# Will this change to a Trainium2 kernel pass its check?

The kernel runs 3 model parts in a row (fastc, vitl, phimoe) on the 8 cores of one Trainium2 chip. It is written with Tile and Bass and kept as a source tree under src/, which a build step joins into one file. The check builds it, runs it in the instruction-level simulator with the race detector on, and compares the outputs with a reference. The source before the change passes.

## The change

~~~diff
--- a/src/common/attention.py
+++ b/src/common/attention.py
@@ -16,8 +16,9 @@
         self.t = {k: env.tile(f"{name}_{k}") for k in ("p", "low", "best", "inv")}
         self.bound, self.chunks = bound, 0
         self.wide = [sec.bank(b, 1024) for b in WIDE] if bound is None else []
-        scores, sums, line = (SCORES, (SUMS,), LINE) if bound is None else ((0, 1, 2, 3), (4, 5), 6)
-        self.scores, self.sum_banks, self.line = [sec.bank(b) for b in scores], [sec.bank(b) for b in sums], sec.bank(line)
+        sums, line = ((SUMS,), LINE) if bound is None else ((4, 5), 6)
+        self.scores = [sec.bank(b) for b in SCORES] if bound is None else [sec.bank(b, 1024) for b in WIDE]
+        self.sum_banks, self.line = [sec.bank(b) for b in sums], sec.bank(line)
         self.free = [None] * RING
         self.pieces = self.steps = 0
         self.clock = 0.0
@@ -52,34 +53,41 @@
         take = lambda: nc.scalar.activation(target, shape, ACT.Copy)
         return sec.add("scalar", 0.2 + n * P / 1200, take, rows, [head.q], self.clock, drains=self.line)
     def weighted(self, head, first, n, ready, write):
-        sec, nc, t = self.sec, self.env.nc, self.t
-        width, bank = head.v.shape[2], self.sum_banks[self.chunks % len(self.sum_banks)]
+        sec, nc, t, size = self.sec, self.env.nc, self.t, n * P
+        width, bank, bound = head.v.shape[2], self.sum_banks[self.chunks % len(self.sum_banks)], self.bound
         self.chunks += 1
-        bias = 0.0 if self.bound is None else self.bound.shift[:, head.index : head.index + 1]
-        shift = [] if self.bound is None else [self.bound.tile]
+        group = 1 if bound is None else 2
         sums = bank[:, : n * width].rearrange("p (a b) -> p a b", a=n)
-        last, base = None, self.clock + 0.5
-        for r in range(self.tiles):
-            b, p = self.steps % len(self.scores), self.steps % RING
+        weights = t["p"][:].rearrange("p (a g) f -> p a g f", g=group)
+        bias, shift = (0.0, []) if bound is None else (bound.shift[:, head.index : head.index + 1], [bound.tile])
+        last, base, cost = None, self.clock + 0.5, 0.15 + group * size / 1200
+        for step, r in enumerate(range(0, self.tiles, group)):
+            ps, p = self.scores[self.steps % len(self.scores)], self.steps % (RING // group)
             self.steps += 1
-            prio = base + r * (0.1 + n * P / 1200)
-            def scores(ps=self.scores[b], r=r):
-                q = head.span(head.q, first, n)
-                out = ps[:, : n * P] if len(q.shape) == 2 else ps[:, : n * P].rearrange("p (a b) -> p a b", a=n)
-                return nc.tensor.matmul(out, head.tile(head.k, r), q, start=True, stop=True)
-            made = sec.add("tensor", 0.01 + n * P / RATE, scores, [ready if self.bound is None else None, *head.after], [head.q, head.k], prio, fills=self.scores[b])
-            exp = lambda ps=self.scores[b], p=p: nc.scalar.activation(t["p"][:, p, : n * P], ps[:, : n * P], ACT.Exp, bias=bias, scale=self.scale)
-            weights = sec.add("scalar", 0.1 + n * P / 1200, exp, [made, self.free[p], ready], [t["p"], *shift], prio, drains=self.scores[b])
+            prio = base + step * cost
+            def scores(ps=ps, r=r):
+                for g in range(group):
+                    q, out = head.span(head.q, first, n), ps[:, 512 * g : 512 * g + size]
+                    out = out if len(q.shape) == 2 else out.rearrange("p (a b) -> p a b", a=n)
+                    made = nc.tensor.matmul(out, head.tile(head.k, r + g), q, start=True, stop=True)
+                return made
+            after = [ready if bound is None else None, *head.after]
+            made = sec.add("tensor", group * (0.01 + size / RATE), scores, after, [head.q, head.k], prio, fills=ps)
+            source = ps[:, : 512 * group].rearrange("p (g f) -> p g f", g=group)[:, :, :size]
+            exp = lambda p=p, source=source: nc.scalar.activation(weights[:, p, :, :size], source, ACT.Exp, bias=bias, scale=self.scale)
+            done = sec.add("scalar", cost, exp, [made, self.free[p], ready], [t["p"], *shift], prio, drains=ps)
             def mixes(r=r, p=p):
-                for i in range(n):
-                    w = t["p"][:, p, i * P : i * P + P]
-                    out = nc.tensor.matmul(sums[:, i, :], w, head.v[:, r, :], start=(r, i) == (0, 0), stop=(r, i) == (self.tiles - 1, n - 1))
-                return out
-            after = [weights, last, head.values]
-            last = self.free[p] = sec.add("tensor", 0.042 * n, mixes, after, [t["p"], head.v], prio + 2.0, **into(bank, r == 0))
+                for g in range(group):
+                    for i in range(n):
+                        w, ends = weights[:, p, g, i * P : i * P + P], (r + g, i)
+                        flags = {"start": ends == (0, 0), "stop": ends == (self.tiles - 1, n - 1)}
+                        made = nc.tensor.matmul(sums[:, i, :], w, head.v[:, r + g, :], **flags)
+                return made
+            after = [done, last, head.values]
+            last = self.free[p] = sec.add("tensor", 0.042 * n * group, mixes, after, [t["p"], head.v], prio + 2.0, **into(bank, r == 0))
         total, inv = sums[:, :, width - 1], t["inv"][:, self.chunks - 1, :]
-        if self.bound is not None:
-            self.clock += self.tiles * (0.1 + n * P / 1200)
+        if bound is not None:
+            self.clock = base + cost * self.tiles / group
             low = lambda src=total: nc.vector.tensor_scalar_max(inv[:, :n], src, 1e-36)
             last, total = sec.add("vector", 0.12, low, [last], [t["inv"]], base, drains=bank), inv[:, :n]
         invert = lambda: nc.vector.reciprocal(inv[:, :n], total)
--- a/src/common/bound.py
+++ b/src/common/bound.py
@@ -1,7 +1,7 @@
 import numpy as np
 from concourse import mybir
 from src.common.base import ALU, BF16, F32, P, X
-LIMIT, SLACK = 23.0, 1.01
+LIMIT, SLACK = 40.0, 1.01
 def plan(name, heads, tokens, stage):
     shapes = {"sq": ((2 * heads, tokens), BF16), "norm": ((5,), F32), "shift": ((2,), F32), "safe": ((2,), mybir.dt.int32)}
     return {f"{name}_{k}": (*shape, stage, stage) for k, shape in shapes.items()}
--- a/src/common/env.py
+++ b/src/common/env.py
@@ -8,6 +8,7 @@
     "minus_half": ((1,), F32, "start", "pout"),
     "mean512": ((P,), BF16, "start", "pout"),
     "zeros": ((512,), BF16, "start", "pout"),
+    "spot": ((1,), F32, "start", "pout"),
     "marker": ((1,), BF16, "start", "pout"),
 }
 class Env:
@@ -17,7 +18,8 @@
         self.semaphores = Semaphores(tc)
         self.stream = None
         nc = self.nc
-        self.zeros = arena.tile("zeros")
+        self.zeros, self.spot = arena.tile("zeros"), arena.tile("spot")
+        nc.vector.memset(self.spot[:], 0.0)
         nc.vector.memset(self.zeros[:], 0.0)
         self.ident, self.ident32, self.minus_half, self.mean = (arena.tile(n) for n in ("ident", "ident32", "minus_half", "mean512"))
         eye = nc.inline_tensor(np.eye(P, dtype=ml_dtypes.bfloat16), name="eye")
--- a/src/common/section.py
+++ b/src/common/section.py
@@ -27,6 +27,9 @@
     def idle(self, count, bank, width=512):
         for _ in range(count):
             self.zeros_task(self.bank(bank, width), -9)
+    def preload(self, func):
+        spot = self.env.spot
+        self.add("scalar", 1.3, lambda: self.env.nc.scalar.activation(spot[:1], spot[:1], func), [], [spot], -9)
     def zeros_task(self, bank, prio, at=0.0):
         self.add("tensor", ZEROS, lambda: self._zeros(bank), [], [self.env.zeros], prio, fills=bank, at=at)
     def _fill(self, order):
--- a/src/fastc/attention.py
+++ b/src/fastc/attention.py
@@ -14,7 +14,8 @@
     bounded = background is not None
     nc, sec = env.nc, env.section("fastc_attention" if bounded else "fastc_attention_again")
     if bounded:
-        sec.idle(18, 0)
+        sec.idle(30, 7)
+        sec.preload(ACT.Exp)
     rows, send = env.tile("mix_rows"), env.tile("mix_send")
     gaps = lambda x: x[: c.HEAD, : 8 * c.OWN].rearrange("p (r f) -> p r f", r=8)[:, :, c.A]
     flat = lambda x: x[: c.HEAD, 8 * c.OWN :].rearrange("p (r f) -> p r f", r=8)
--- a/src/schedule.py
+++ b/src/schedule.py
@@ -3,6 +3,7 @@
 from src.common.columns import Columns, plan
 from src.common.env import spread
 from src.common.exchange import exchange
+from src.common.base import ACT
 from src.common.norms import norm_tasks, scaled
 from src.fastc import attention as fa
 from src.fastc import config as fc
@@ -31,7 +32,7 @@
     late = [f"phimoe_{k}" for k in ("v_past", "q0", "q1", "kv", "o0")]
     move = lambda key, before: order.insert([k for k, _ in order].index(before), order.pop([k for k, _ in order].index(key)))
     move("phimoe_k_past", "vitl_up0")
-    for key in late:
+    for key in late[:3]:
         move(key, "vitl_down2")
     return order, late
 def start(env, cols):
@@ -70,6 +71,9 @@
 def tail(env, cols, got, edge, taps):
     sec, two, three = env.section("fastc_tail", warm=7), cols["f_two"], cols["f_three"]
     sec.idle(14, 7)
+    sec.preload(ACT.Silu)
+    vh.prepare(sec, env)
+    ph.prepare(sec, env, cols["p_cols"])
     t, n, x1, x2, x3, x4 = (norm_tiles(env), *(env.tile(k) for k in ("ln_n", "x1", "x2", "x3", "x4")))
     own = lambda k, size: env.tile(k)[:, :, :size]
     ends = fa.project_out(sec, env, two, got, x1, x2, (0, 1, 2, 3))
@@ -102,6 +106,7 @@
 def second_layer_rest(env, cols, got):
     sec, third, nc = env.section("vitl_up", warm=7), cols["v_cols"], env.nc
     sec.idle(8, 7)
+    sec.preload(ACT.Silu)
     x, base, last_bias, bias = (env.tile(k) for k in ("v_x", "v_base", "vitl_b_down", "mlp_bias"))
     ends = va.project_out(sec, env, got, (0, 1))
     ready = vm.norm(sec, env, third, x, ends, (2, 3))
@@ -109,8 +114,9 @@
     ready.append(sec.add("gpsimd", 0.1, lambda: nc.gpsimd.tensor_scalar_mul(bias[:], third("b_up"), vc.SLOPE), [], [bias, third.tile], -1))
     vm.up(sec, env, ready, (0, 1, 2, 3))
     sec.run()
-    env.stream.ahead("vitl_down7")
+    env.stream.ahead("phimoe_o0")
     sec = env.section("vitl_down")
+    sec.preload(ACT.Exp)
     vm.down(sec, env, (4, 5))
     sec.run()
     env.stream.ahead("phimoe_o1")
@@ -131,8 +137,6 @@
                 cols[name].turn(i)
             def background(sec):
                 conv.tap_weights(sec, env, cols["f_three"], taps)
-                vh.prepare(sec, env)
-                ph.prepare(sec, env, cols["p_cols"])
             fa.attend(env, q, k, v, values, background)
             bound.redo(env, "f_at", lambda: fa.attend(env, q, k, v, values))
             x.send()()
@@ -141,10 +145,10 @@
         n_all, n_mine = env.tile("n_all"), env.tile("n_mine")
         with exchange(env, ("repeat", [(n_all[:], n_mine[:], "R p f -> S p R f")])) as x:
             tail(env, cols, mix_all, env.tile("edge"), taps)
-            stream.ahead("vitl_up4")
+            stream.ahead("vitl_up7")
             x.send()()
         marker = mark(env, n_all)
-        stream.ahead("phimoe_o0", marker)
+        stream.ahead("phimoe_q1", marker)
         base = env.tile("v_base")
         for i in range(2):
             part = slice(512 * i, 512 * i + 512)
--- a/src/vitl/attention.py
+++ b/src/vitl/attention.py
@@ -1,6 +1,6 @@
 from src.common.attention import Attention, Head
 from src.common.bound import Bound
-from src.common.base import ALU, P
+from src.common.base import ACT, ALU, P
 from src.vitl import config as c
 from src.vitl import heads
 CHUNKS = [(0, 2), (2, 3), (5, 3)]
@@ -9,7 +9,8 @@
 def attend(env, n, bounded):
     nc, sec = env.nc, env.section("vitl_attention" if bounded else "vitl_attention_again")
     if bounded:
-        sec.idle(32, 0)
+        sec.idle(34, 7)
+        sec.preload(ACT.Exp)
     rows, send, bias = env.tile("v_rows"), env.tile("vmix_send"), env.tile("b_folded")
     made = heads.project(sec, env, n, (4, 5, 6, 7), -2.0)
     bound = None
~~~

## Review

The diff adds preload and the "spot" tile in src/common/section.py and src/common/env.py, and moves work through sec.add with drains and fills. This look starts at the preload hunk: how does a section order its tasks, fill and drain banks, and lower them to instructions?

~~~text
$ cat -n src/common/section.py | sed -n '1,80p'
1	ZEROS = 0.22
2	LATENCY = 0.07
3	ENGINES = ("tensor", "scalar", "vector", "gpsimd")
4	class Task:
5	    def __init__(self, engine, cost, emit, after, uses, prio, at=0.0):
6	        self.engine, self.cost, self.emit, self.uses, self.prio, self.at = engine, cost, emit, uses, prio, at
7	        self.after = [t for t in after if t is not None]
8	        self.end = self.count = None
9	class Semaphores:
10	    def __init__(self, tc):
11	        self.sets = [{e: tc.alloc_semaphore(f"{e}_tasks{i}") for e in ENGINES} for i in range(2)]
12	        self.turn = 0
13	    def next(self):
14	        self.turn += 1
15	        return self.sets[self.turn % 2]
16	class Section:
17	    def __init__(self, env, name, warm=None):
18	        self.env, self.name, self.tasks, self.banks, self.users = env, name, [], {}, {}
19	        self.warm = None if warm is None else self.bank(warm)
20	    def bank(self, first, width=512):
21	        if first not in self.banks:
22	            self.banks[first] = self.env.bank(first, [width])
23	        return self.banks[first]
24	    def _zeros(self, bank=None):
25	        zeros, out = self.env.zeros, self.warm if bank is None else bank
26	        return self.env.nc.tensor.matmul(out[:, :512], zeros[:, :128], zeros[:], start=True, stop=True)
27	    def idle(self, count, bank, width=512):
28	        for _ in range(count):
29	            self.zeros_task(self.bank(bank, width), -9)
30	    def zeros_task(self, bank, prio, at=0.0):
31	        self.add("tensor", ZEROS, lambda: self._zeros(bank), [], [self.env.zeros], prio, fills=bank, at=at)
32	    def _fill(self, order):
33	        out, end = [], None
34	        for t in order:
35	            if t.engine == "tensor":
36	                start = t.end - t.cost
37	                gap = start - end if end is not None else 0.0
38	                if gap > 2 * ZEROS:
39	                    for _ in range(min(int((gap - ZEROS) / ZEROS), 16)):
40	                        out.append(Task("tensor", ZEROS, self._zeros, (), [self.warm, self.env.zeros], 0))
41	                end = t.end
42	            out.append(t)
43	        return out
44	    def add(self, engine, cost, emit, after=(), uses=(), prio=None, fills=None, drains=None, at=0.0):
45	        bank = fills if fills is not None else drains
46	        if bank is not None:
47	            users, uses = self.users.setdefault(id(bank), []), [*uses, bank]
48	            if fills is not None:
49	                after, users[:] = [*after, *users], []
50	        task = Task(engine, cost, emit, after, uses, len(self.tasks) if prio is None else prio, at)
51	        if bank is not None:
52	            users.append(task)
53	        self.tasks.append(task)
54	        return task
55	    def order(self):
56	        left = {e: [t for t in self.tasks if t.engine == e] for e in ENGINES}
57	        free, out = dict.fromkeys(ENGINES, 0.0), []
58	        while any(left.values()):
59	            best = None
60	            for e, tasks in left.items():
61	                ready = [(max([free[e], t.at] + [d.end + (0 if d.engine == e == "tensor" else LATENCY) for d in t.after]), t.prio, i) for i, t in enumerate(tasks) if all(d.end is not None for d in t.after)]
62	                if ready:
63	                    start = min(r[0] for r in ready)
64	                    _, prio, i = min((r for r in ready if r[0] <= max(start, free[e]) + 1e-9), key=lambda r: r[1])
65	                    if best is None or (start, prio) < best[:2]:
66	                        best = (start, prio, e, i)
67	            assert best, f"{self.name}: tasks wait for each other"
68	            start, _, e, i = best
69	            t = left[e].pop(i)
70	            t.end = free[e] = start + t.cost
71	            out.append(t)
72	        self.length = max(t.end for t in out)
73	        busy = {e: sum(t.cost for t in out if t.engine == e) for e in ENGINES}
74	        print(f"[section {self.name}] {self.length:.1f} us", {e: round(b, 1) for e, b in busy.items()}, len(out))
75	        return out
76	    def run(self):
77	        order = self.order()
78	        order = order if self.warm is None else self._fill(order)
79	        sems, counts, done = self.env.semaphores.next(), dict.fromkeys(ENGINES, 0), {}
80	        for t in order:
~~~

Lines 44 to 54 show that a fill waits for the bank's earlier users and a drain waits for none by itself; lines 20 to 23 key a bank on its first number, so width is fixed by the first caller. The lowering begins at line 76. How does run turn the order into semaphore waits, and what do uses reserve, for spot and the wide banks of the diff?

~~~text
$ cat -n src/common/section.py | sed -n '76,125p'
76	    def run(self):
77	        order = self.order()
78	        order = order if self.warm is None else self._fill(order)
79	        sems, counts, done = self.env.semaphores.next(), dict.fromkeys(ENGINES, 0), {}
80	        for t in order:
81	            counts[t.engine] += 1
82	            t.count = counts[t.engine]
83	            for tile in t.uses:
84	                done.setdefault(id(tile), (tile, {}))[1][t.engine] = t.count
85	        keys = {(sems[e], n): [] for e, n in counts.items() if n}
86	        for tile, last in done.values():
87	            for e, n in last.items():
88	                keys.setdefault((sems[e], n), []).append(tile)
89	        engine = lambda e: getattr(self.env.nc, e)
90	        with self.env.tc.tile_critical(name=self.name, done=keys):
91	            seen = {e: dict.fromkeys(ENGINES, 0) for e in ENGINES}
92	            for t in order:
93	                need = {}
94	                if t.engine == "gpsimd" and t.count > 1:
95	                    need["gpsimd"] = t.count - 1
96	                for d in t.after:
97	                    if d.engine != "tensor" or t.engine != "tensor":
98	                        need[d.engine] = max(need.get(d.engine, 0), d.count)
99	                for e, n in need.items():
100	                    if seen[t.engine][e] < n:
101	                        engine(t.engine).wait_ge(sems[e], n)
102	                        seen[t.engine][e] = n
103	                t.emit().then_inc(sems[t.engine], 1)
~~~

The section code read so far leaves open how the attention class places its banks; the diff changes self.scores, the ring index and the clock there. What are WIDE, SCORES, SUMS, LINE and RING, and which shape does the tile p have before the change?

~~~text
$ cat -n src/common/attention.py | sed -n '1,80p'
1	from src.common.norms import into
2	from src.common.base import ACT, ALU, BF16, F32, P, X
3	RING = 6
4	RATE = 1900.0
5	WIDE, SCORES, SUMS, LINE = (0, 2), (4, 5), 6, 7
6	def plan(name, stage):
7	    shapes = {"p": ((RING, 512), BF16), "low": ((8, 4), BF16), "best": ((8, 4, 2), F32), "inv": ((8, 4), F32)}
8	    return {f"{name}_{k}": (*shape, stage, stage) for k, shape in shapes.items()}
9	class Head:
10	    def __init__(self, q, k, v, row, tile, span, pieces, after=(), index=0):
11	        self.q, self.k, self.v, self.row, self.tile, self.span, self.pieces, self.after, self.index = q, k, v, row, tile, span, pieces, list(after), index
12	        self.values = None
13	class Attention:
14	    def __init__(self, sec, env, name, tiles, scale, bound=None):
15	        self.sec, self.env, self.tiles, self.scale = sec, env, tiles, scale
16	        self.t = {k: env.tile(f"{name}_{k}") for k in ("p", "low", "best", "inv")}
17	        self.bound, self.chunks = bound, 0
18	        self.wide = [sec.bank(b, 1024) for b in WIDE] if bound is None else []
19	        scores, sums, line = (SCORES, (SUMS,), LINE) if bound is None else ((0, 1, 2, 3), (4, 5), 6)
20	        self.scores, self.sum_banks, self.line = [sec.bank(b) for b in scores], [sec.bank(b) for b in sums], sec.bank(line)
21	        self.free = [None] * RING
22	        self.pieces = self.steps = 0
23	        self.clock = 0.0
24	    def largest(self, head, first, n, chunk):
25	        if self.bound is not None:
26	            return self.bound.made
27	        sec, nc, t, rows = self.sec, self.env.nc, self.t, []
28	        for i in range(n):
29	            best, low = t["best"][:, chunk, i, :], t["low"][:, chunk, i : i + 1]
30	            found = []
31	            for piece, parts in enumerate(head.pieces):
32	                b = self.pieces % 2
33	                self.pieces += 1
34	                width = max(place + cols.shape[-1] if len(cols.shape) == 2 else place + cols.shape[1] * cols.shape[2] for cols, place in parts)
35	                cost = 0.16 + width / 960
36	                def products(parts=parts, ps=self.wide[b], i=i):
37	                    for cols, place in parts:
38	                        size = cols.shape[1] if len(cols.shape) == 2 else cols.shape[1] * cols.shape[2]
39	                        out = nc.tensor.matmul(ps[:, place : place + size], head.tile(head.q, first + i), cols, start=True, stop=True)
40	                    return out
41	                made = sec.add("tensor", 0.01 + width / RATE, products, head.after, [head.q, head.k], self.clock, fills=self.wide[b])
42	                self.clock += cost
43	                reduce = lambda ps=self.wide[b], w=width, piece=piece, best=best: nc.vector.reduce_max(best[:, piece : piece + 1], ps[:, :w], X)
44	                found.append(sec.add("vector", cost, reduce, [made], [t["best"]], self.clock, drains=self.wide[b]))
45	            end = lambda low=low, best=best: nc.vector.tensor_reduce(low, best[:, : len(head.pieces)], X, ALU.max, negate=True)
46	            done = sec.add("vector", 0.08, end, found, [t["best"], t["low"]], self.clock)
47	            turn = lambda low=low, i=i: nc.tensor.matmul(self.line[head.row : head.row + 1, i * P : i * P + P], low, self.env.ident[:], start=True, stop=True)
48	            rows.append(sec.add("tensor", 0.08, turn, [done, *rows[-1:]], [t["low"], self.env.ident], self.clock + 0.3, **into(self.line, i == 0)))
49	        line = self.line[head.row : head.row + 1, : n * P]
50	        target = head.span(head.q, first, n)[head.row : head.row + 1]
51	        shape = line if len(target.shape) == 2 else line.rearrange("p (a b) -> p a b", a=n)
52	        take = lambda: nc.scalar.activation(target, shape, ACT.Copy)
53	        return sec.add("scalar", 0.2 + n * P / 1200, take, rows, [head.q], self.clock, drains=self.line)
54	    def weighted(self, head, first, n, ready, write):
55	        sec, nc, t = self.sec, self.env.nc, self.t
56	        width, bank = head.v.shape[2], self.sum_banks[self.chunks % len(self.sum_banks)]
57	        self.chunks += 1
58	        bias = 0.0 if self.bound is None else self.bound.shift[:, head.index : head.index + 1]
59	        shift = [] if self.bound is None else [self.bound.tile]
60	        sums = bank[:, : n * width].rearrange("p (a b) -> p a b", a=n)
61	        last, base = None, self.clock + 0.5
62	        for r in range(self.tiles):
63	            b, p = self.steps % len(self.scores), self.steps % RING
64	            self.steps += 1
65	            prio = base + r * (0.1 + n * P / 1200)
66	            def scores(ps=self.scores[b], r=r):
67	                q = head.span(head.q, first, n)
68	                out = ps[:, : n * P] if len(q.shape) == 2 else ps[:, : n * P].rearrange("p (a b) -> p a b", a=n)
69	                return nc.tensor.matmul(out, head.tile(head.k, r), q, start=True, stop=True)
70	            made = sec.add("tensor", 0.01 + n * P / RATE, scores, [ready if self.bound is None else None, *head.after], [head.q, head.k], prio, fills=self.scores[b])
71	            exp = lambda ps=self.scores[b], p=p: nc.scalar.activation(t["p"][:, p, : n * P], ps[:, : n * P], ACT.Exp, bias=bias, scale=self.scale)
72	            weights = sec.add("scalar", 0.1 + n * P / 1200, exp, [made, self.free[p], ready], [t["p"], *shift], prio, drains=self.scores[b])
73	            def mixes(r=r, p=p):
74	                for i in range(n):
75	                    w = t["p"][:, p, i * P : i * P + P]
76	                    out = nc.tensor.matmul(sums[:, i, :], w, head.v[:, r, :], start=(r, i) == (0, 0), stop=(r, i) == (self.tiles - 1, n - 1))
77	                return out
78	            after = [weights, last, head.values]
79	            last = self.free[p] = sec.add("tensor", 0.042 * n, mixes, after, [t["p"], head.v], prio + 2.0, **into(bank, r == 0))
80	        total, inv = sums[:, :, width - 1], t["inv"][:, self.chunks - 1, :]
~~~

WIDE is banks 0 and 2 at 1024, and a bounded attention takes sums 4 and 5 and line 6; p has RING 6 rows. Done lists per engine the last count for each used tile. The wide bounded scores now depend on who asks for a bank first and with what width. Which places in src/ request banks, idle banks, build an Attention or call prepare?

~~~text
$ grep -rnE '\.bank\(|\.idle\(|Attention\(|prepare\(|tap_weights|preload|env\.section\(|Bound\(' src
src/vitl/mlp.py:17:        ps, part = sec.bank(banks[i]).bitcast(BF16), slice(512 * i, 512 * i + 512)
src/vitl/mlp.py:24:        turned = sec.add("tensor", 0.35, turn, [made], [n, env.ident], fills=sec.bank(banks[i]))
src/vitl/mlp.py:31:            out.append(sec.add("scalar" if i else "vector", 0.35 if i else 0.25, take, [turned], [h, cols.tile], drains=sec.bank(banks[i])))
src/vitl/mlp.py:36:    ring = [sec.bank(b) for b in banks]
src/vitl/mlp.py:53:        ps, part, made = sec.bank(banks[half]), slice(512 * half, 512 * half + 512), None
src/vitl/attention.py:10:    nc, sec = env.nc, env.section("vitl_attention" if bounded else "vitl_attention_again")
src/vitl/attention.py:12:        sec.idle(32, 0)
src/vitl/attention.py:18:        bound = Bound(sec, env, "v_at", heads_of, c.SCALE, 7, made, -1.0)
src/vitl/attention.py:19:    att = Attention(sec, env, "v_at", c.T // P, c.SCALE, bound)
src/vitl/attention.py:52:        ps, cols = sec.bank(banks[i]), slice(512 * i, 512 * i + 512)
src/vitl/heads.py:13:    b, bias, ps = env.tile("b_a16"), env.tile("b_folded"), sec.bank(bank)
src/vitl/heads.py:24:def prepare(sec, env):
src/vitl/heads.py:39:    ring, done, job = [sec.bank(b) for b in banks], [], 0
src/vitl/heads.py:65:        ps = sec.bank(banks[j])
src/schedule.py:50:    zeros, bank = env.zeros, env.bank(7, [512])
src/schedule.py:57:    return h, base, raw, fh.prepare(env)
src/schedule.py:61:    sec, one, two = env.section("fastc_first", warm=7), cols["f_one"], cols["f_two"]
src/schedule.py:71:    sec, two, three = env.section("fastc_tail", warm=7), cols["f_two"], cols["f_three"]
src/schedule.py:72:    sec.idle(14, 7)
src/schedule.py:103:    sec, third, nc = env.section("vitl_up", warm=7), cols["v_cols"], env.nc
src/schedule.py:104:    sec.idle(8, 7)
src/schedule.py:113:    sec = env.section("vitl_down")
src/schedule.py:133:                conv.tap_weights(sec, env, cols["f_three"], taps)
src/schedule.py:134:                vh.prepare(sec, env)
src/schedule.py:135:                ph.prepare(sec, env, cols["p_cols"])
src/common/section.py:19:        self.warm = None if warm is None else self.bank(warm)
src/common/section.py:22:            self.banks[first] = self.env.bank(first, [width])
src/common/section.py:29:            self.zeros_task(self.bank(bank, width), -9)
src/common/bound.py:16:        tokens, ps, select = sq.shape[2], sec.bank(bank), env.tile("pair_sum")
src/common/columns.py:24:        nc, rows, ps = self.env.nc, self.rows, sec.bank(bank)
src/common/columns.py:31:        ps = self.env.bank(bank, [P], BF16)
src/common/attention.py:18:        self.wide = [sec.bank(b, 1024) for b in WIDE] if bound is None else []
src/common/attention.py:20:        self.scores, self.sum_banks, self.line = [sec.bank(b) for b in scores], [sec.bank(b) for b in sums], sec.bank(line)
src/common/norms.py:7:    mean, var = sec.bank(banks[0]), sec.bank(banks[1])
src/phimoe/output.py:7:    ps = env.bank(bank, [BLOCKS, c.HALF])
src/phimoe/output.py:18:    ps = env.bank(bank, [8, c.N], x.dtype)
src/phimoe/output.py:36:            ps = env.bank(banks[2 * i + j], [512], y.dtype)[: c.N]
src/phimoe/attention.py:11:    ps = env.bank(banks[0], [2, ROWS])
src/phimoe/attention.py:17:    s = env.bank(banks[1], [c.CACHE + 1])[:ROWS]
src/phimoe/attention.py:28:    turned = env.bank(banks[2], [3, ROWS], BF16)
(61 lines in all)
~~~

The diff reorders the weight stream in src/schedule.py through late, move and ahead, and moves prepare into tail; the section lines read do not show those. How does the schedule list the stream order, and where are the exchanges, marks and ahead calls placed?

~~~text
$ cat -n src/schedule.py | sed -n '14,93p'
14	from src.phimoe import output as po
15	from src.vitl import attention as va
16	from src.vitl import config as vc
17	from src.vitl import heads as vh
18	from src.vitl import mlp as vm
19	STAGES = ("start", "f1", "e1", "att", "e2", "tail", "e3", "vatt", "e4", "vout", "ptok", "patt", "pout")
20	ORDERED = {mybir.EngineType.PE, mybir.EngineType.Activation, mybir.EngineType.DVE, mybir.EngineType.Pool}
21	def vectors(ins):
22	    one, two, three = fc.vectors(ins)
23	    return [("f_one", one, "f1"), ("f_two", two, "tail"), ("f_three", three, "tail"), ("v_cols", vc.vectors(ins), "vout"), ("p_cols", pc.vectors(ins), "patt")]
24	def plans(ins):
25	    out = {}
26	    for name, specs, last in vectors(ins):
27	        out |= plan(name, specs, "f1", last)
28	    return out
29	def loads(ins):
30	    order = fc.loads(ins) + vc.loads(ins) + pc.loads(ins)
31	    late = [f"phimoe_{k}" for k in ("v_past", "q0", "q1", "kv", "o0")]
32	    move = lambda key, before: order.insert([k for k, _ in order].index(before), order.pop([k for k, _ in order].index(key)))
33	    move("phimoe_k_past", "vitl_up0")
34	    for key in late:
35	        move(key, "vitl_down2")
36	    return order, late
37	def start(env, cols):
38	    nc, sync = env.nc, env.nc.sync
39	    rows = inputs.load_tokens(env, sync)
40	    env.stream.ahead("fastc_v")
41	    cols["f_one"].load(nc.gpsimd)
42	    cols["f_two"].load(nc.scalar)
43	    for name in ("f_three", "v_cols", "p_cols"):
44	        cols[name].load(sync)
45	    for name in ("vitl_b_o", "vitl_b_down"):
46	        spread(env, name, sync)
47	    pa.load_mask(env, sync)
48	    bound.load(env, sync)
49	    ph.load_gain(env, sync)
50	    zeros, bank = env.zeros, env.bank(7, [512])
51	    def warm(count):
52	        for _ in range(count):
53	            nc.tensor.matmul(bank[:], zeros[:, :128], zeros[:], start=True, stop=True)
54	    h, base = inputs.first_norm(env, cols["f_one"], rows, (1, 2), warm)
55	    raw, edge = inputs.load_tables(env, nc.gpsimd)
56	    nc.gpsimd.memset(env.tile("rot")[:], 0.0)
57	    return h, base, raw, fh.prepare(env)
58	def norm_tiles(env):
59	    return {n: env.tile(f"ln_{n}") for n in ("xb", "c", "sq", "rstd")}
60	def first_half(env, cols, h, base, raw):
61	    sec, one, two = env.section("fastc_first", warm=7), cols["f_one"], cols["f_two"]
62	    x = env.tile("x1")
63	    ends = ffn.feed_forward(sec, env, one, "f1", h, [], base, [None] * fc.K, x, ((0, 1, 2), (3, 4)))
64	    out, n, rot = env.tile("qkv_h"), env.tile("ln_n"), env.tile("rot")
65	    turned = [two.turn_tasks(sec, 6, 4.0), *inputs.table_tasks(sec, env, raw, 6, 6.0), *fh.arrange_weights(sec, env, 7.0)]
66	    write = scaled(sec, env, out, n, two("g_a"), two("b_a"), [two.tile])
67	    ready = norm_tasks(sec, env, norm_tiles(env), x, ends, (5, 6), fc.EPS, write, [x])
68	    fh.project(sec, env, two, rot, env.tile("w_heads"), out, [*ready, *turned], (0, 1, 2, 3, 4))
69	    sec.run()
70	def tail(env, cols, got, edge, taps):
71	    sec, two, three = env.section("fastc_tail", warm=7), cols["f_two"], cols["f_three"]
72	    sec.idle(14, 7)
73	    t, n, x1, x2, x3, x4 = (norm_tiles(env), *(env.tile(k) for k in ("ln_n", "x1", "x2", "x3", "x4")))
74	    own = lambda k, size: env.tile(k)[:, :, :size]
75	    ends = fa.project_out(sec, env, two, got, x1, x2, (0, 1, 2, 3))
76	    h = env.tile("cv_h")
77	    ready = norm_tasks(sec, env, t, x2, ends, (5, 6), fc.EPS, scaled(sec, env, h, n, two("g_c"), two("b_c"), [two.tile]), [x2])
78	    vh.fold_biases(sec, env, cols["v_cols"], 6, 16.0)
79	    vh.fold_weights(sec, env, cols["v_cols"], 900, 20.0)
80	    ready = conv.gated(sec, env, three, h, ready, edge, (0, 1, 2, 3))
81	    y, ends = conv.convolve(sec, env, taps, ready, (0, 1))
82	    s = env.tile("cv_s")
83	    ready = norm_tasks(sec, env, t, y, ends, (5, 6), fc.EPS, conv.activated(sec, env, three, s, n), [y])
84	    ends = conv.project_out(sec, env, three, s, ready, x2, x3, (0, 1, 2, 3))
85	    half, base = env.tile("f2_half"), env.tile("f2_base")
86	    halved = sec.add("gpsimd", 0.1, lambda: env.nc.gpsimd.tensor_scalar_mul(half[:], three("b_f2down"), 0.5), [], [half, three.tile])
87	    bases = [
88	        sec.add("gpsimd", 0.4, lambda k=k: env.nc.gpsimd.tensor_scalar_add(base[:, k, :], x3[:, k, :], half[:, k : k + 1]), [ends[k], halved], [base, x3, half])
89	        for k in range(fc.K)
90	    ]
91	    h = env.tile("f2_h")
92	    ready = norm_tasks(sec, env, t, x3, ends, (5, 6), fc.EPS, scaled(sec, env, h, n, three("g_f2"), three("b_f2"), [three.tile]), [x3])
93	    ends = ffn.feed_forward(sec, env, three, "f2", h, ready, base, bases, x4, ((0, 1, 2), (3, 4)))
~~~

The stream.ahead targets in the diff move to vitl_up7, phimoe_q1 and phimoe_o0, and the hunks of src/schedule.py do not show what ahead does. How does the stream hold its slots, issue its loads and free them, so that a target further on could block?

~~~text
$ cat -n src/common/stream.py | sed -n '1,60p'
1	from concourse import mybir
2	from src.common.base import P
3	SLOT, SLOTS, LATE = 4096, 13, 5
4	class Stream:
5	    def __init__(self, env, loads, late):
6	        self.env, self.loads, self.order, self.tiles, self.slots = env, dict(loads), [k for k, _ in loads], {}, {}
7	        early = [k for k in self.order if k not in late]
8	        self.place = {k: i % SLOTS for i, k in enumerate(early)} | {k: SLOTS + i for i, k in enumerate(late)}
9	        self.sems = [env.tc.alloc_semaphore(f"slot{i}") for i in range(SLOTS + LATE)]
10	    def ahead(self, key, behind=None):
11	        while key not in self.tiles:
12	            name = self.order[len(self.tiles)]
13	            self._load(name, self.place[name], behind)
14	            behind = None
15	    def _load(self, key, i, behind):
16	        env, (shape, pieces) = self.env, self.loads[key]
17	        size = 1
18	        for n in shape[1:]:
19	            size *= n
20	        assert size <= SLOT, (key, shape)
21	        slot = env.arena.tile("ring", i) if i < SLOTS else env.arena.tile("late_ring", i - SLOTS)
22	        names = "abcd"[: len(shape) - 1]
23	        view = slot[: shape[0], :size].rearrange(f"p ({' '.join(names)}) -> p {' '.join(names)}", **dict(zip(names, shape[1:])))
24	        with env.tc.tile_critical(name="load_" + key, done={(self.sems[i], 16 * len(pieces)): [slot[:]]}) as section:
25	            for index, src in pieces:
26	                env.nc.sync.dma_start(view[index], src).then_inc(self.sems[i], 16)
27	        if behind is not None:
28	            wait = mybir.DependencyInfo(mybir.DependencyClass.Sync, mybir.DependencyReason.DATA)
29	            env.tc.add_manual_dep(section, behind.ins.name, wait, reason="loads wait for the exchange")
30	        self.tiles[key], self.slots[key] = view, slot
31	    def take(self, key):
32	        return self.tiles[key]
33	def rows_of(w, first, count, lo=0, hi=None):
34	    return w[first * P : (first + count) * P, lo : w.shape[1] if hi is None else hi].rearrange("(k p) n -> p k n", p=P)
35	ALL = (slice(None),)
~~~

ahead loads in order into a slot of a ring of 13, or a late slot, on the sync queue. In tail, fold_biases and fold_weights stand at lines 78 and 79, and the diff puts vh.prepare into that same section, where waits come from after lists and, on gpsimd, also from the task before on that engine (section.py:94-95). Which tiles does prepare write, and do the fold tasks name them as predecessors?

~~~text
$ cat -n src/vitl/heads.py | sed -n '9,72p'
9	        then = lambda k=k: nc.vector.scalar_tensor_tensor(out[:, k, :], w[:, k + c.KY, :], cols("g_a", k + c.KY), top[:, 0, :], ALU.mult, ALU.add)
10	        last = sec.add("vector", 0.55, then, [made], [top, out, slot, cols.tile], prio)
11	def fold_biases(sec, env, cols, bank, at):
12	    nc, w, slot = env.nc, env.stream.take("vitl_qkv"), env.stream.slots["vitl_qkv"]
13	    b, bias, ps = env.tile("b_a16"), env.tile("b_folded"), sec.bank(bank)
14	    rounded = sec.add("vector", 0.1, lambda: nc.vector.tensor_copy(b[:], cols("b_a")), [], [b, cols.tile])
15	    def columns():
16	        for i in range(3):
17	            for k in range(c.K):
18	                last = nc.tensor.matmul(ps[:, i : i + 1], w[:, k, i * P : i * P + P], b[:, k : k + 1], start=k == 0, stop=k == c.K - 1)
19	        return last
20	    made = sec.add("tensor", 1.0, columns, [rounded], [slot, b], fills=ps, at=at)
21	    for i, name in enumerate(("b_q", "b_k", "b_v")):
22	        add = lambda i=i, name=name: nc.vector.tensor_add(bias[:, i : i + 1], ps[:, i : i + 1], cols(name))
23	        sec.add("vector", 0.15, add, [made], [bias, cols.tile], drains=ps)
24	def prepare(sec, env):
25	    nc = env.nc
26	    fill = lambda tile, part, value: sec.add("gpsimd", 0.9, lambda: nc.gpsimd.memset(part, value), [], [tile], 900)
27	    for h in range(2):
28	        other = slice(c.HEAD - h * c.HEAD, 2 * c.HEAD - h * c.HEAD)
29	        q, k, v = (env.tile(f"v{t}{h}") for t in "qkv")
30	        fill(q, q[other, :], 0.0)
31	        zeros = fill(k, k[other, :], 0.0)
32	        ones = lambda k=k, h=h: nc.gpsimd.memset(k[c.ONES[h] : c.ONES[h] + 1, :], 1.0)
33	        sec.add("gpsimd", 0.9, ones, [zeros], [k], 901)
34	        fill(v, v[:, :, c.HEAD :], 1.0)
35	def project(sec, env, n, banks, prio):
36	    nc = env.nc
37	    folded, bias = env.tile("w_folded"), env.tile("b_folded")
38	    n4 = n.rearrange("p r (k t) -> p r k t", k=c.KY)
39	    ring, done, job = [sec.bank(b) for b in banks], [], 0
40	    for i, t in ((1, "k"), (0, "q")):
41	        for j in range(2):
42	            b = job % len(ring)
43	            job += 1
44	            def run(i=i, j=j, ps=ring[b]):
45	                out = ps[:].rearrange("p (a b) -> p a b", a=4)
46	                for k in range(c.KY):
47	                    last = nc.tensor.matmul(out, folded[:, k, i * P : i * P + P], n4[:, 4 * j : 4 * j + 4, k, :], start=k == 0, stop=k == c.KY - 1)
48	                return last
49	            made = sec.add("tensor", 1.0, run, [], [n, folded], prio, fills=ring[b])
50	            for h in range(2):
51	                half, tile = slice(h * c.HEAD, h * c.HEAD + c.HEAD), env.tile(f"v{t}{h}")
52	                out, src = tile[half, j * 512 : j * 512 + 512], ring[b][half, :]
53	                if h:
54	                    take = lambda out=out, src=src, half=half, i=i: nc.vector.tensor_scalar_add(out, src, bias[half, i : i + 1])
55	                else:
56	                    take = lambda out=out, src=src, half=half, i=i: nc.scalar.activation(out, src, ACT.Identity, bias=bias[half, i : i + 1])
57	                done.append(sec.add("vector" if h else "scalar", 0.7, take, [made], [tile, bias], prio, drains=ring[b]))
58	    return done
59	def project_values(sec, env, n, banks, prio):
60	    nc = env.nc
61	    folded = env.tile("w_folded")
62	    n4 = n.rearrange("p r (k t) -> p r k t", k=c.KY)
63	    done = [[], []]
64	    for j in range(2):
65	        ps = sec.bank(banks[j])
66	        def run(j=j, ps=ps):
67	            for r in range(4):
68	                for k in range(c.KY):
69	                    out = ps[:, r * P : r * P + P]
70	                    last = nc.tensor.matmul(out, n4[:, 4 * j + r, k, :], folded[:, k, 256:384], start=k == 0, stop=k == c.KY - 1)
71	            return last
72	        made = sec.add("tensor", 1.2, run, [], [n, folded], prio, fills=ps)
~~~

prepare writes vq, vk and vv tiles with gpsimd memsets, and the fold lines touch other names, so lines 11 to 34 show no shared tile for fold_biases. The ring of 13 slots remains: an ahead target too far on could wait for a slot read only after the exchange. In what order are the weights listed, and where are the ahead calls?

~~~text
$ grep -rnE 'rows_of\(|def loads|ALL\b|ahead\(|\("?f?"?(vitl|phimoe)_[a-z0-9_{}]*", *\(|f"(fastc|vitl|phimoe)_|Stream\(|late_ring|"ring"' src
src/main.py:16:    ring = {"ring": ((SLOTS, SLOT), BF16, "start", "pout"), "late_ring": ((LATE, SLOT), BF16, "e3", "pout")}
src/main.py:21:        env.stream = Stream(env, *schedule.loads(ins))
src/vitl/config.py:2:from src.common.stream import ALL, rows_of
src/vitl/config.py:9:    return {f"vitl_w_{n}": (None, every) for n in "qkv"} | {f"vitl_b_{n}": (every,) for n in "qkv"}
src/vitl/config.py:10:def loads(ins):
src/vitl/config.py:12:    qkv = [((slice(None), slice(None), slice(128 * i, 128 * i + 128)), rows_of(w(n), 0, K)) for i, n in enumerate("qkv")]
src/vitl/config.py:14:    out += [(f"o{i}", ([128, 4, D], [(ALL, rows_of(w("o"), 4 * i, 4))])) for i in range(2)]
src/vitl/config.py:15:    out += [(f"up{i}", ([128, K, 512], [(ALL, rows_of(w("up"), 0, K, 512 * i, 512 * i + 512))])) for i in range(8)]
src/vitl/config.py:16:    out += [(f"down{i}", ([128, 4, D], [(ALL, rows_of(w("down"), 4 * i, 4))])) for i in range(8)]
src/vitl/mlp.py:38:        b, key = i % len(ring), f"vitl_up{i}"
src/vitl/mlp.py:55:            key = f"vitl_down{g // 4}"
src/vitl/attention.py:55:                w = env.stream.take(f"vitl_o{r // 4}")
src/vitl/attention.py:58:        made = sec.add("tensor", 2.1, run, [], [got, *(env.stream.slots[f"vitl_o{r}"] for r in range(2))], fills=ps)
src/schedule.py:29:def loads(ins):
src/schedule.py:31:    late = [f"phimoe_{k}" for k in ("v_past", "q0", "q1", "kv", "o0")]
src/schedule.py:40:    env.stream.ahead("fastc_v")
src/schedule.py:112:    env.stream.ahead("vitl_down7")
src/schedule.py:116:    env.stream.ahead("phimoe_o1")
src/schedule.py:127:        stream.ahead("fastc_f2down1", marker)
src/schedule.py:140:        stream.ahead("vitl_up1", marker)
src/schedule.py:144:            stream.ahead("vitl_up4")
src/schedule.py:147:        stream.ahead("phimoe_o0", marker)
src/common/stream.py:10:    def ahead(self, key, behind=None):
src/common/stream.py:21:        slot = env.arena.tile("ring", i) if i < SLOTS else env.arena.tile("late_ring", i - SLOTS)
src/common/stream.py:33:def rows_of(w, first, count, lo=0, hi=None):
src/common/stream.py:35:ALL = (slice(None),)
src/phimoe/config.py:1:from src.common.stream import ALL, rows_of
src/phimoe/config.py:7:    out = {f"phimoe_w_{n}": (None, heads) for n in "qkv"} | {"phimoe_w_o": (heads, None)}
src/phimoe/config.py:8:    return out | {f"phimoe_{n}_past": ("hbm", heads, None, None) for n in "kv"}
src/phimoe/config.py:9:def loads(ins):
src/phimoe/config.py:11:    past = lambda name: ([128, HALF, 2, HEAD], [(ALL, w(name)[:, 0].rearrange("b (p t) e -> p b t e", t=2))])
src/phimoe/config.py:15:    out += [(f"q{i}", ([128, KY, 512], [(ALL, half(w("w_q"), i))])) for i in range(2)]
src/phimoe/config.py:17:    out += [(f"o{i}", ([128, 2, D], [(ALL, rows_of(w("w_o"), 2 * i, 2))])) for i in range(2)]
src/phimoe/output.py:10:            w = env.stream.take(f"phimoe_o{g // 2}")
src/phimoe/heads.py:37:    wq = [env.stream.take(f"phimoe_q{i}") for i in range(2)]
src/fastc/config.py:2:from src.common.stream import ALL, rows_of
src/fastc/config.py:10:def loads(ins):
src/fastc/config.py:12:    qk = [((slice(None), i), rows_of(w(name), 0, K)) for i, name in enumerate(("w_q", "w_k"))]
src/fastc/config.py:16:        up = [(f"{f}up{i}", ([128, K, size], [(ALL, rows_of(w(f"w_{f}up"), 0, K, size * i, size * i + size))])) for i in range(UP_LOADS[f])]
src/fastc/config.py:17:        down = [(f"{f}down{i}", ([128, 8, D], [(ALL, rows_of(w(f"w_{f}down"), 8 * i, 8))])) for i in range(2)]
(46 lines in all)
~~~

Lines src/vitl/config.py:14-16 and src/schedule.py:33 put vitl_up7 11 places after the qkv load, so its 13-slot ring predecessor stands two places before qkv, likely fastc. Open: two key tiles per wide fill need an even count, and no other task may take a half of banks 0 to 3 as a tile of its own. Does src/vitl/attention.py meet both, per the hunk there?

~~~text
$ cat -n src/vitl/attention.py | sed -n '6,62p'
6	CHUNKS = [(0, 2), (2, 3), (5, 3)]
7	def _span(t, i, n):
8	    return t[:, i * P : (i + n) * P]
9	def attend(env, n, bounded):
10	    nc, sec = env.nc, env.section("vitl_attention" if bounded else "vitl_attention_again")
11	    if bounded:
12	        sec.idle(32, 0)
13	    rows, send, bias = env.tile("v_rows"), env.tile("vmix_send"), env.tile("b_folded")
14	    made = heads.project(sec, env, n, (4, 5, 6, 7), -2.0)
15	    bound = None
16	    if bounded:
17	        heads_of = [tuple(env.tile(f"v{t}{h}")[:] for t in "qk") for h in range(2)]
18	        bound = Bound(sec, env, "v_at", heads_of, c.SCALE, 7, made, -1.0)
19	    att = Attention(sec, env, "v_at", c.T // P, c.SCALE, bound)
20	    chunks = [(0, 4), (4, 4)] if bounded else CHUNKS
21	    at = []
22	    for h in range(2):
23	        q, k = env.tile(f"vq{h}"), env.tile(f"vk{h}")
24	        pieces = [[(_span(k, 4 * i, 4), 512 * i) for i in range(2)]]
25	        at.append(Head(q, k, env.tile(f"vv{h}"), c.ONES[h], lambda x, i: _span(x, i, 1), _span, pieces, made, h))
26	    steps = [(chunk, h) for chunk in chunks for h in range(2)]
27	    ready = att.largest(at[0], *chunks[0], 0)
28	    values = heads.project_values(sec, env, n, (4, 5), 0.5)
29	    last = values[1][-1]
30	    for h in range(2):
31	        at[h].values = last
32	    for i, ((first, count), h) in enumerate(steps):
33	        after = att.largest(at[steps[i + 1][1]], *steps[i + 1][0], i + 1) if i + 1 < len(steps) else None
34	        def even_out(sums, inv, tasks, bank, i=i, h=h, count=count):
35	            for r in range(count):
36	                scale = nc.scalar.mul if h else nc.vector.tensor_scalar_mul
37	                even = lambda r=r, scale=scale: scale(rows[:, i // 2 % 2, r, h, :], sums[:, r, : c.HEAD], inv[:, r : r + 1])
38	                end = sec.add("scalar" if h else "vector", 0.22, even, tasks, [rows, att.t["inv"]], att.clock, drains=bank)
39	            return end
40	        even = att.weighted(at[h], first, count, ready, even_out)
41	        if h == 1:
42	            out = send[:, first * P : (first + count) * P]
43	            def place(ps, tasks, out=out):
44	                return sec.add("vector", 0.3 + count / 16, lambda: nc.vector.tensor_scalar_add(out, ps, bias[:, 2:3]), tasks, [send, bias], att.clock, drains=att.line)
45	            att.turn(lambda r, i=i: rows[:, i // 2 % 2, r].rearrange("p h e -> p (h e)"), count, [even], P, place)
46	        ready = after
47	    sec.run()
48	    return send
49	def project_out(sec, env, got, banks):
50	    nc, base, x, ends = env.nc, env.tile("v_base"), env.tile("v_x"), []
51	    for i in range(2):
52	        ps, cols = sec.bank(banks[i]), slice(512 * i, 512 * i + 512)
53	        def run(ps=ps, cols=cols):
54	            for r in range(8):
55	                w = env.stream.take(f"vitl_o{r // 4}")
56	                last = nc.tensor.matmul(ps[:], got[:, r, :], w[:, r % 4, cols], start=r == 0, stop=r == 7)
57	            return last
58	        made = sec.add("tensor", 2.1, run, [], [got, *(env.stream.slots[f"vitl_o{r}"] for r in range(2))], fills=ps)
59	        add = lambda ps=ps, cols=cols: nc.vector.tensor_tensor(x[:, cols], ps[:], base[:, cols], ALU.add)
60	        ends.append(sec.add("vector", 0.7, add, [made], [x, base], drains=ps))
61	    return ends
~~~

The lines of src/vitl/attention.py asked for alongside this bear on one user of the wide banks; the hunk in src/fastc/attention.py is the other, with idle moved to bank 7 and a background. Which banks, tile count, and head layout does the fastc section use, and who else fills bank 7?

~~~text
$ cat -n src/fastc/attention.py | sed -n '1,70p'
1	from src.common.attention import Attention, Head
2	from src.common.bound import Bound
3	from src.common.base import ACT, ALU, BF16, P
4	from src.fastc import config as c
5	CHUNKS = [(0, 2), (2, 3), (5, 3), (8, 2)]
6	def _tile(t, i):
7	    start = i * c.OWN if i < 8 else 8 * c.OWN + (i - 8) * P
8	    return t[:, start : start + P]
9	def _span(t, i, n):
10	    if i >= 8:
11	        return t[:, 8 * c.OWN + (i - 8) * P : 8 * c.OWN + (i - 8 + n) * P]
12	    return t[:, : 8 * c.OWN].rearrange("p (r f) -> p r f", r=8)[:, i : i + n, c.B]
13	def attend(env, q, k, v, values, background=None):
14	    bounded = background is not None
15	    nc, sec = env.nc, env.section("fastc_attention" if bounded else "fastc_attention_again")
16	    if bounded:
17	        sec.idle(18, 0)
18	    rows, send = env.tile("mix_rows"), env.tile("mix_send")
19	    gaps = lambda x: x[: c.HEAD, : 8 * c.OWN].rearrange("p (r f) -> p r f", r=8)[:, :, c.A]
20	    flat = lambda x: x[: c.HEAD, 8 * c.OWN :].rearrange("p (r f) -> p r f", r=8)
21	    close = [sec.add(e, 0.3, lambda e=e, x=x: copy(nc, e, flat(x), gaps(x)), [], [x], -5) for e, x in (("vector", q), ("scalar", k), ("gpsimd", v))]
22	    pieces = [[(_span(k, 4 * i, 4), 0), (_tile(k, 8 + i), 512)] for i in range(2)]
23	    head = Head(q, k, values, c.HEAD, _tile, _span, pieces, close[:2])
24	    bound = None
25	    if bounded:
26	        bound = Bound(sec, env, "f_at", [(q[:, : 8 * c.OWN], k[:, : 8 * c.OWN])], c.SCALE, 7, [], -4)
27	    att = Attention(sec, env, "f_at", c.T // P, c.SCALE, bound)
28	    chunks = [(0, 4), (4, 4), (8, 2)] if bounded else CHUNKS
29	    ready = att.largest(head, *chunks[0], 0)
30	    turned = att.line.bitcast(BF16)[:, : 10 * c.HEAD].rearrange("p (a b) -> p a b", a=10)
31	    def turn_values():
32	        for i in range(c.T // P):
33	            last = nc.tensor.transpose(turned[:, i, :], _tile(v, i)[: c.HEAD], env.ident[: c.HEAD, : c.HEAD])
34	        return last
35	    made = sec.add("tensor", 0.6, turn_values, [close[2]], [v, env.ident], 1.0, fills=att.line)
36	    head.values = sec.add("scalar", 0.7, lambda: nc.scalar.copy(values[:, :, : c.HEAD], turned), [made], [values], 1.5, drains=att.line)
37	    for j, (first, n) in enumerate(chunks):
38	        after = att.largest(head, *chunks[j + 1], j + 1) if j + 1 < len(chunks) else None
39	        def scale(sums, inv, after, bank, j=j, n=n):
40	            for i in range(n):
41	                even = lambda i=i: nc.vector.tensor_scalar_mul(rows[:, j % 2, i, :], sums[:, i, : c.HEAD], inv[:, i : i + 1])
42	                last = sec.add("vector", 0.19, even, after, [rows, att.t["inv"]], att.clock, drains=bank)
43	            return last
44	        even = att.weighted(head, first, n, ready, scale)
45	        att.turn(lambda i, j=j: rows[:, j % 2, i, :], n, [even], c.HEAD, lambda ps, last, first=first, n=n: place(sec, env, send, ps, first, n, last, att))
46	        ready = after
47	    if bounded:
48	        background(sec)
49	    sec.run()
50	    return send
51	def copy(nc, engine, out, src):
52	    return nc.scalar.copy(out, src) if engine == "scalar" else getattr(nc, engine).tensor_copy(out, src)
53	def place(sec, env, send, ps, first, n, last, att):
54	    nc = env.nc
55	    add = lambda engine, cost, out, src: sec.add(engine, cost, lambda: copy(nc, engine, out, src), last, [send], att.clock, drains=att.line)
56	    if first < 8:
57	        out = [add("vector", 0.3 + n / 16, send[: c.HEAD, first : first + n, 4:132], ps.rearrange("p (s t) -> p s t", s=n))]
58	        edge = lambda to, src: sec.add("gpsimd", 0.2, lambda: nc.gpsimd.tensor_copy(to, src), out[:1], [send], att.clock)
59	        left, right = min(first + n, 7), max(first, 1)
60	        edge(send[: c.HEAD, first + 1 : left + 1, 0:4], send[: c.HEAD, first:left, 128:132])
61	        edge(send[: c.HEAD, right - 1 : first + n - 1, 132:136], send[: c.HEAD, right : first + n, 4:8])
62	        if first == 0:
63	            edge(send[: c.HEAD, 7, 172:176], send[: c.HEAD, 0, 4:8])
64	            sec.add("gpsimd", 0.1, lambda: nc.gpsimd.memset(send[: c.HEAD, 7, 132:136], 0.0), last, [send], att.clock)
65	        return out
66	    own = ps.rearrange("p (s t) -> p s t", s=8)
67	    out = [add("vector", 0.4, send[: c.HEAD, :, 140:172], own)]
68	    out.append(add("vector", 0.15, send[: c.HEAD, 1:8, 136:140], own[:, 0:7, 28:32]))
69	    out.append(add("vector", 0.15, send[: c.HEAD, 0:7, 172:176], own[:, 1:8, 0:4]))
70	    out.append(add("vector", 0.15, send[: c.HEAD, 0, 0:4], own[:, 7, 28:32]))
~~~

Yes: line 14 projects into banks 4 to 7, line 28 into 4 and 5, bound takes bank 7, so with the idle fills moved to bank 7 neither attend asks for a half of banks 0 to 3; fastc slices ten tiles of a count c.T // P. Open from the diff: prepare runs two stages later, in tail (src/schedule.py:19), and LIMIT rises. Which tiles end at att or e2, and how do LIMIT, SLACK, gain and shift enter?

~~~text
$ grep -rnE '"(att|e2)"\)|gain|LIMIT|SLACK|shift\b|safe|def prepare|^ +T,|^T\b|T = |memset' src
src/vitl/config.py:3:T, D, FF, HEAD = 1024, 1024, 4096, 64
src/vitl/attention.py:10:    nc, sec = env.nc, env.section("vitl_attention" if bounded else "vitl_attention_again")
src/vitl/heads.py:24:def prepare(sec, env):
src/vitl/heads.py:26:    fill = lambda tile, part, value: sec.add("gpsimd", 0.9, lambda: nc.gpsimd.memset(part, value), [], [tile], 900)
src/vitl/heads.py:32:        ones = lambda k=k, h=h: nc.gpsimd.memset(k[c.ONES[h] : c.ONES[h] + 1, :], 1.0)
src/schedule.py:49:    ph.load_gain(env, sync)
src/schedule.py:56:    nc.gpsimd.memset(env.tile("rot")[:], 0.0)
src/common/arena.py:4:LIMIT, BANK = 204 * 1024, 2048
src/common/arena.py:30:        assert self.top <= LIMIT, f"the plan takes {self.top} bytes of {LIMIT}"
src/common/bound.py:4:LIMIT, SLACK = 23.0, 1.01
src/common/bound.py:6:    shapes = {"sq": ((2 * heads, tokens), BF16), "norm": ((5,), F32), "shift": ((2,), F32), "safe": ((2,), mybir.dt.int32)}
src/common/bound.py:15:        sq, norm, shift, safe = (env.tile(f"{name}_{k}") for k in ("sq", "norm", "shift", "safe"))
src/common/bound.py:38:        factor = -512 * 0.5 * scale * SLACK
src/common/bound.py:39:        self.made = sec.add("vector", 0.13, lambda: nc.vector.tensor_scalar_mul(shift[:, :n], ps[:, :n], factor), [made], [shift], prio, drains=ps)
src/common/bound.py:40:        small = lambda: nc.vector.tensor_single_scalar(safe[:1, :n], shift[:1, :n], -LIMIT, ALU.is_gt)
src/common/bound.py:41:        last = sec.add("vector", 0.1, small, [self.made], [safe, shift], prio)
src/common/bound.py:43:            sec.add("vector", 0.1, lambda: nc.vector.tensor_tensor(safe[:1, :1], safe[:1, :1], safe[:1, 1:2], ALU.min), [last], [safe], prio)
src/common/bound.py:44:        self.shift, self.tile = shift, shift
src/common/bound.py:46:    safe = env.nc.values_load(env.tile(f"{name}_safe")[:1, :1], min_val=0, max_val=1)
src/common/bound.py:47:    with env.tc.If(safe < 1, preferred_fallthrough_block=False):
src/common/columns.py:19:            self.env.nc.vector.memset(self.raw[:], 0.0)
src/common/env.py:21:        nc.vector.memset(self.zeros[:], 0.0)
src/common/env.py:26:        nc.vector.memset(self.minus_half[:], -0.5)
src/common/env.py:27:        nc.vector.memset(self.mean[:], 1.0 / 512)
src/common/attention.py:58:        bias = 0.0 if self.bound is None else self.bound.shift[:, head.index : head.index + 1]
src/common/attention.py:59:        shift = [] if self.bound is None else [self.bound.tile]
src/common/attention.py:72:            weights = sec.add("scalar", 0.1 + n * P / 1200, exp, [made, self.free[p], ready], [t["p"], *shift], prio, drains=self.scores[b])
src/common/norms.py:38:def scaled(sec, env, out, n_tile, gain, bias, uses):
src/common/norms.py:44:            last = lambda: nc.scalar.activation(out[:, k, :n], n_tile[:, k, :n], ACT.Identity, bias=bias[:, k : k + 1], scale=gain[:, k : k + 1])
src/common/norms.py:46:        last = lambda: nc.vector.tensor_scalar(out[:, k, :n], n_tile[:, k, :n], gain[:, k : k + 1], bias[:, k : k + 1], ALU.mult, ALU.add)
src/common/norms.py:60:def gain_bias(env, out, n, gain, bias):
src/common/norms.py:62:        env.nc.vector.tensor_scalar(out[:, k], n[:, k], gain[:, k : k + 1], bias[:, k : k + 1], ALU.mult, ALU.add)
src/phimoe/plan.py:9:    "ph_gain": ((c.K,), BF16, "start", "patt"),
src/phimoe/attention.py:21:    shift, total = low[:ROWS, 0:1], low[:ROWS, 1:2]
src/phimoe/attention.py:22:    nc.vector.tensor_reduce(shift, s, X, ALU.max, negate=True)
src/phimoe/attention.py:23:    nc.vector.tensor_scalar_mul(shift, shift, c.SCALE)
src/phimoe/attention.py:24:    nc.scalar.activation(p[:ROWS], s, ACT.Exp, bias=shift, scale=c.SCALE, accum_out=total)
src/phimoe/heads.py:4:FIRST = 96
src/phimoe/heads.py:15:def load_gain(env, queue):
src/phimoe/heads.py:16:    for tile, name in (("ph_gain", "phimoe_g_a"), ("ph_bias", "phimoe_b_a")):
(63 lines in all)
~~~

Line 40 of src/common/bound.py shows LIMIT as the shift threshold and line 9 of src/phimoe/plan.py keeps ph_gain to patt; cut at 40 of 63, the output did not show which tiles end at att or e2. From src/common/arena.py:4 and 30: how are tiles and PSUM banks placed, does the plan admit spot, and what orders a 1024-wide bank against earlier owners?

~~~text
$ cat -n src/common/arena.py | sed -n '1,60p'
1	import concourse.bass as bass
2	from concourse import mybir
3	from src.common.base import F32, P
4	LIMIT, BANK = 204 * 1024, 2048
5	def size_of(shape, dtype):
6	    n = mybir.dt.size(dtype)
7	    for s in shape:
8	        n *= s
9	    return -(-n // 32) * 32
10	def pack(entries, stages):
11	    index = {s: i for i, s in enumerate(stages)}
12	    span = {name: (index[e[2]], index[e[3]], size_of(*e[:2])) for name, e in entries.items()}
13	    at = {}
14	    for name in sorted(span, key=lambda n: (-span[n][2], span[n][0], n)):
15	        first, last, size = span[name]
16	        taken = sorted((at[o], at[o] + span[o][2]) for o in at if span[o][0] <= last and first <= span[o][1])
17	        place = 0
18	        for lo, hi in taken:
19	            if lo - place >= size:
20	                break
21	            place = max(place, hi)
22	        at[name] = place
23	    return at, max(at[n] + span[n][2] for n in at)
24	class Arena:
25	    def __init__(self, tc, stack, stages, plans):
26	        self.entries = {name: entry for plan in plans for name, entry in plan.items()}
27	        assert len(self.entries) == sum(len(p) for p in plans), "a name is planned twice"
28	        self.tiles = {}
29	        self.at, self.top = pack(self.entries, stages)
30	        assert self.top <= LIMIT, f"the plan takes {self.top} bytes of {LIMIT}"
31	        self.sbuf = stack.enter_context(tc.tile_pool(name="arena", bufs=1))
32	        self.psum = stack.enter_context(tc.tile_pool(name="banks", bufs=1, space=bass.MemoryType.PSUM))
33	    def tile(self, name, part=None):
34	        shape, dtype = self.entries[name][:2]
35	        if part is not None:
36	            offset, label = self.at[name] + part * size_of(shape[1:], dtype), f"{name}{part}"
37	            return self.sbuf.tile([P, *shape[1:]], dtype, name=label, tag=label, offset=offset)
38	        if name not in self.tiles:
39	            self.tiles[name] = self.sbuf.tile([P, *shape], dtype, name=name, tag=name, offset=self.at[name])
40	        return self.tiles[name]
41	    def bank(self, first, shape, dtype=F32):
42	        return self.psum.tile([P, *shape], dtype, name=f"bank{first}", tag=f"bank{first}_{size_of(shape, dtype)}", offset=first * BANK)
~~~

Partly: src/common/arena.py:10-23 shares an address between tiles only if their stages do not overlap, line 9 rounds spot up to 32 bytes, line 42 puts a wide bank at first times BANK. These lines show neither top nor what orders a new bank tile against earlier owners. Does the changed kernel pass the check?

## Verdict

1. Bounded attention now makes two score tiles per exp in wide banks 0-1 and 2-3. src/vitl/attention.py:14, 18 and 28 ask for banks 4 to 7, src/fastc/attention.py:26 for 7. The fill waits for the drain (section.py:44-54, 96-102), so no lost wait is seen. fastc slices ten tiles, vitl 1024 / P; both counts are likely even.
2. Rows of p: three pairs replace six rows; each exp still waits for self.free[p], its last product. Closed by the diff.
3. Idle on bank 7: these fills are added first and have priority -9, and section.py:64 picks the lowest number among the ready tasks, so project and Bound follow on the tensor engine.
4. prepare in tail: vitl memsets touch vq, vk, vv; heads.py:11-34 shows no fold task using them, and section.py:83-88 reports them to Tile. The phimoe body was not read; ph_gain lasts to patt. Its other tiles stay open.
5. Stream: late keeps five slots (stream.py:7-8). vitl_up7 likely reuses a fastc f2 slot freed in tail; kv and o0 likely come after vitl_down7 in their own slots. A blocked sync queue weighs most, but looks unlikely; fastc order and the kv reader stay open.
6. LIMIT 40: the smallest weight is about exp(-80), 1.8e-35, above the 1e-36 floor, likely finite in bf16.
7. spot takes 32 bytes; arena top was not read, so memory stays open. The build likely fits it. The change likely passes.

Forecast: passes.

## The check

~~~text
tile_stack_fastc_vitl_phimoe.py: 30 modules, 1617 lines
Relative error of output 0 in the simulator: 3.944e-03
Relative error of output 1 in the simulator: 4.787e-03
Relative error of output 2 in the simulator: 5.568e-03
1 passed
~~~

## What the pass rests on

The check passed, with relative errors of 3.944e-03, 4.787e-03 and 5.568e-03. Two wide pairs now replace four single score banks, and in src/common/section.py:44-54 only the drain entered for exp makes a later fill wait for it. Taking that entry away while keeping the bank in uses asks: does the score fill overrun the exp that still reads?

In src/common/attention.py, drains=ps on the exp enters it among the users of the wide score bank, so that the matmuls two steps later, which fill the same bank, wait for the scalar engine to have read it. Without that entry the fill finds the earlier fill alone among the users, and section.py:97 gives no semaphore wait between two tensor tasks. The tensor engine can then write new scores into the pair while exp still reads the old ones. The bank stays in uses, so section.py:83-88 still lists it at its last scalar count. The race detector should likely stop the run.

~~~diff
--- a/src/common/attention.py
+++ b/src/common/attention.py
@@ -75,7 +75,7 @@
             made = sec.add("tensor", group * (0.01 + size / RATE), scores, after, [head.q, head.k], prio, fills=ps)
             source = ps[:, : 512 * group].rearrange("p (g f) -> p g f", g=group)[:, :, :size]
             exp = lambda p=p, source=source: nc.scalar.activation(weights[:, p, :, :size], source, ACT.Exp, bias=bias, scale=self.scale)
-            done = sec.add("scalar", cost, exp, [made, self.free[p], ready], [t["p"], *shift], prio, drains=ps)
+            done = sec.add("scalar", cost, exp, [made, self.free[p], ready], [t["p"], *shift, ps], prio)
             def mixes(r=r, p=p):
                 for g in range(group):
                     for i in range(n):
~~~

The build succeeds and the run likely stops with a RaceCondition in fastc_attention, on PSUM in banks 0 to 3, between a tensor matmul of scores and a scalar exp that reads the same pair.

~~~text
tile_stack_fastc_vitl_phimoe.py: 30 modules, 1617 lines
E   concourse.bass_interp.WorkerRaceCondition: Worker process crashed during simulation: 1 (exit code 1), 2 (exit code 1), 4 (exit code 1), 5 (exit code 1), 7 (exit code 1), 8 (exit code 1)
E   Worker 1 raised bass_rust.PsumBankConflict: PSUM bank conflict (core 0): Activation READ(bank0_954) and the earlier PE WRITE(bank0_954) both use PSUM bank 0, partitions 0-31, and nothing orders them: the earlier instruction is PE instruction #412 and engine Activation is only synchronized with PE instructions through #409. Two engines may not access one 2048-byte PSUM bank within the same 32-partition quadrant at the same time, reads included and whether or not their bytes overlap (here partitions 0-127 on PE and 0-127 on Activation): the bank is one single-ported RAM per partition and the hardware does not arbitrate. On trn2 the NEFF runs to completion and NRT reports TRAINIUM_NC_ERROR_TYPE_PSUM_COLLISION (NRT_EXEC_COMPLETED_WITH_ERR, code 1004), a colliding read can return corrupted data and a colliding Activation or DVE write is mostly dropped; measured for every pairing of a PE write, an Activation read or write and a DVE read or write in one block, clean across quadrants and across banks. Order the two with a semaphore wait, or put them on different banks. (neuron-cc's sched
E   Prior Instruction I-1106 :  PE Matmult out=[dt.float32@bank0_954_set:[[1024, 128], [1, 512]]] in=[dt.bfloat16@q_all_303_set:[[1600, 128], [168, 4], [1, 128]], dt.bfloat16@k_all_304_set+672:[[1600, 128], [1, 128]]] start_tensor_calc=True stop_tensor_calc=True tile_size=(128, 128) tile_position=(0, 0)  layer=timed_kernel
E   Current Instruction I-1109 : ACT Activation wait:S[DVE_88]>=21 out=[dt.bfloat16@f_at_p_950_set:[[3072, 128], [1, 1024]]] in=[dt.float32@bank0_954_set:[[1024, 128], [1, 1024]], dt.float32@f_at_shift_948_set:[[2, 128], [1, 1]], 0.125, 0] func=ActivationFunctionType.Exp  update:S[scalar_tasks0]++1 layer=timed_kernel
E   Prior WRITE AP: PhysicalAccessPattern(ap=[[1024, 128], [1, 512]], offset=0, dtype=dt.float32, dynamic_ap_info=None, memref='bank0_954', memsetref='bank0_954_set', shape_register=None, bass_ap=None)
E   Current READ AP: PhysicalAccessPattern(ap=[[1024, 128], [1, 1024]], offset=0, dtype=dt.float32, dynamic_ap_info=None, memref='bank0_954', memsetref='bank0_954_set', shape_register=None, bass_ap=None)
E   Prior Instruction Traceback:
E     File "test_sim_stack_fastc_vitl_phimoe.py", line 1161, in test_tile_stack_fastc_vitl_phimoe
E       _rtest()
E     File "test_sim_stack_fastc_vitl_phimoe.py", line 867, in test_tile_stack_fastc_vitl_phimoe
E       _ret = tile_stack_fastc_vitl_phimoe_kernel(tc, ins, outs)
E     File "src/main.py:22, in tile_stack_fastc_vitl_phimoe_kernel
E       schedule__run(env)
E     File "src/schedule.py:140, in schedule__run
E       fastc_attention__attend(env, q, k, v, values, background)
E     File "src/fastc/attention.py:50, in fastc_attention__attend
E       sec.run()
E     File "src/common/section.py:106, in run
E       t.emit().then_inc(sems[t.engine], 1)
E     File "src/common/attention.py:72, in scores
E       made = nc.tensor.matmul(out, head.tile(head.k, r + g), q, start=True, stop=True)
E   Current Instruction Traceback:
E     File "test_sim_stack_fastc_vitl_phimoe.py", line 1161, in test_tile_stack_fastc_vitl_phimoe
E       _rtest()
E     File "test_sim_stack_fastc_vitl_phimoe.py", line 867, in test_tile_stack_fastc_vitl_phimoe
E       _ret = tile_stack_fastc_vitl_phimoe_kernel(tc, ins, outs)
E     File "src/main.py:22, in tile_stack_fastc_vitl_phimoe_kernel
E       schedule__run(env)
E     File "src/schedule.py:140, in schedule__run
E       fastc_attention__attend(env, q, k, v, values, background)
E     File "src/fastc/attention.py:50, in fastc_attention__attend
E       sec.run()
E     File "src/common/section.py:106, in run
E       t.emit().then_inc(sems[t.engine], 1)
E     File "src/common/attention.py:77, in <lambda>
E       exp = lambda p=p, source=source: nc.scalar.activation(weights[:, p, :, :size], source, common_base__ACT.Exp, bias=bias, scale=self.scale)
E   (The other workers' errors are in this exception's `raised`, and on stderr.)
1 failed
~~~

## Why

In src/common/attention.py the changed bounded attention fills two wide PSUM score pairs in turn, starting at banks 0 and 2. Each exp is entered with drains=ps, so src/common/section.py:44-54 puts it among the tasks that the next fill of that pair comes after, and lines 96-102 turn this into a semaphore wait. With that entry the check passed. Without it, and with ps still in uses, worker 1 raised PsumBankConflict in fastc_attention: nothing ordered the exp reading bank0_954 with the score matmul, PE instruction #412. The runs do not isolate the moved prepare calls, the stream order, LIMIT, spot or the preloads.

In these runs the kernel passed where each exp of src/common/attention.py was entered as a drain of its score bank, and failed where that bank was merely listed in uses.

Read before the verdict: src/common/section.py:1-80, src/common/section.py:76-125, src/common/attention.py:1-80, src/schedule.py:14-93, src/common/stream.py:1-60, src/vitl/heads.py:9-72, src/vitl/attention.py:6-62, src/fastc/attention.py:1-70, src/common/arena.py:1-60.
